# Will this change to a Trainium2 kernel pass its check?

The kernel runs 3 model parts in a row (stable3, qwenmoe, mobilellm) on the 8 cores of one Trainium2 chip. It is written with Tile and Bass and kept as a source tree under src/, which a build step joins into one file. The check builds it, runs it in the instruction-level simulator with the race detector on, and compares the outputs with a reference. The source before the change passes.

## The change

~~~diff
--- a/src/mobilellm/attend.py
+++ b/src/mobilellm/attend.py
@@ -88,6 +88,7 @@
     a = dve.inc(nc.vector.tensor_copy(out=pt[:], in_=ps[:96, 0:256].rearrange("p (s r) -> p s r", s=2)[:, :, 0:108]))
     pe.wait(nc.scalar, spread)
     b = act.inc(nc.scalar.copy(out=mem["pn"][:], in_=mem.bank[PN][:SEQ, 0:108]))
+    nc.scalar.preload_act_table(ACT.Silu)
     return a, b
 def mix(kit, shown):
     nc, mem, stream = kit.nc, kit.mem, kit.stream
--- a/src/mobilellm/out.py
+++ b/src/mobilellm/out.py
@@ -2,7 +2,7 @@
 from src.common.lines import section
 from src.mobilellm.config import ROWS_MINE, SEQ, TILES
 OUT, SUM = 3, 4
-def run(kit):
+def run(kit, upto):
     nc, mem, stream = kit.nc, kit.mem, kit.stream
     pe, dve, freed = (kit.lines[n] for n in ("pe", "dve", "freed"))
     x2, pay, sq = mem["x2"], mem["pay"], mem["sq4"]
@@ -13,6 +13,8 @@
             for k in range(TILES):
                 mm = nc.tensor.matmul(mem.bank[OUT][:rows, 64 * i:64 * i + 48], lhsT=w[:, k, first:first + rows], rhs=mix[:, k],
                                       start=k == 0, stop=k == TILES - 1)
+                if i == k == 0:
+                    stream.issue(upto, hold=(pe, pe.inc(mm)))
         stream.free(mm, "mo_o")
         freed.wait(nc.vector, stream.count_of("mo_o"))
         for i, (first, rows) in enumerate(ROWS_MINE):
--- a/src/qwenmoe/layer.py
+++ b/src/qwenmoe/layer.py
@@ -25,23 +25,18 @@
                 sec.ends(line, count, mem.bank[b])
         for t in (mem["gain2"], mem["tab16"], mem.bank[7]):
             sec.ends(lines["act"], lines["act"].total, t)
-def rest_begin(kit):
+def rest(kit, experts):
     mem, freed = kit.mem, kit.lines["freed"]
-    with section(kit, "qw_rest_begin") as sec:
-        down.seed(kit, DOWN_B, B)
-        down.matmuls(kit, "b", DOWN_B, B, experts=(0, 1))
-        for name in ("hid2", "place", "y0"):
-            sec.ends(freed, freed.total, mem[name])
-        for b in DOWN_B:
-            sec.ends(freed, freed.total, mem.bank[b])
-def rest_end(kit):
-    mem = kit.mem
-    with section(kit, "qw_rest_end") as sec:
-        done = down.matmuls(kit, "b", DOWN_B, B, experts=(2, 3))
-        counts = down.store(kit, "b", DOWN_B, B, done, mem["part2"], 1152)
+    with section(kit, f"qw_rest{experts[0]}") as sec:
+        if 0 in experts:
+            down.seed(kit, DOWN_B, B)
+        done = down.matmuls(kit, "b", DOWN_B, B, experts=experts)
+        tensors = [mem["hid2"], *(mem.bank[b] for b in DOWN_B)] + [mem["place"], mem["y0"]] * (0 in experts)
+        counts = {freed: freed.total}
+        if 3 in experts:
+            counts = down.store(kit, "b", DOWN_B, B, done, mem["part2"], 1152)
+            tensors.append(mem["part2"])
         for line, count in counts.items():
-            for name in ("hid2", "part2"):
-                sec.ends(line, count, mem[name])
-            for b in DOWN_B:
-                sec.ends(line, count, mem.bank[b])
+            for t in tensors:
+                sec.ends(line, count, t)
 
--- a/src/schedule.py
+++ b/src/schedule.py
@@ -17,8 +17,8 @@
 def loads(ins):
     b = qwenmoe_config.loads_down(ins, "b", qwenmoe_config.B)
     return (stable3_config.loads(ins) + qwenmoe_config.loads_in(ins) + qwenmoe_config.loads_down(ins, "a", qwenmoe_config.A)
-            + stable3_rest.loads(ins) + mobilellm_config.loads_project(ins) + mobilellm_config.loads_past(ins, "k") + b[:2]
-            + mobilellm_config.loads_past(ins, "v") + b[2:] + mobilellm_config.loads_out(ins) + mobilellm_config.loads_mlp(ins))
+            + stable3_rest.loads(ins) + mobilellm_config.loads_project(ins) + mobilellm_config.loads_past(ins, "k") + b[:1]
+            + mobilellm_config.loads_past(ins, "v") + b[1:3] + mobilellm_config.loads_out(ins) + b[3:] + mobilellm_config.loads_mlp(ins))
 def run(tc, ins, outs):
     kit = Kit(tc, ins, outs)
     mem = kit.mem = Arena(kit.nc)
@@ -36,23 +36,24 @@
     vectors.spread(kit)
     head.run(kit)
     x.at("h2").slots_to_all(mem["ht2"], mem["h2t"])
-    qwenmoe.run(kit, "qw_down_b1")
+    qwenmoe.run(kit, "qw_down_b0")
     x.at("y1 parts").features_to_owners(mem["gotf"], mem["part2"], MINE, hold=True)
     stable3_rest.run(kit)
     x.at("row parts").rows_to_owners((mem["got2"], mem["part2"], 0, 1152), (mem["got_o"], mem["part_o"], 0, 512))
 def third_layer(kit, mem, x):
     nc, outs = kit.nc, kit.outs
-    project.run(kit, "mo_down")
+    project.run(kit, "mo_up")
     x.at("qkv parts").sequences_to_owners(mem["gq"], mem["pq"])
     keys.run(kit)
-    qwenmoe.rest_begin(kit)
+    qwenmoe.rest(kit, (0,))
     attend.run(kit)
     x.at("mix").slots_to_all(mem["mt_all"], mem["mt"])
-    qwenmoe.rest_end(kit)
+    qwenmoe.rest(kit, (1, 2))
     outputs.rows(kit, "y1a", "got2", 0, 3, 384, 5)
     outputs.rows(kit, "y0r", "got_o", 0, 1, 512, 6)
-    out.run(kit)
+    out.run(kit, "mo_down")
     x.at("h4").mine_to_all(mem["h4a"], mem["h4b"], mem["pay"], mem["ss_row"], mem["ss_all"])
+    qwenmoe.rest(kit, (3,))
     mlp.run(kit)
     x.at("rest parts").rows_to_owners((mem["got2"], mem["part2"], 1152, 2048))
     x.at("rows").to_rank0(row_pieces(mem["out0"], mem["y0"], 4, 512) + row_pieces(mem["out0"], mem["y0r"], 1, 512, 2048)
~~~

## Review

The diff splits the qwenmoe rest work into three parts around attend, out and the h4 exchange, and moves loads qw_down_b. The diff edits src/schedule.py: in what order do the loads and the third layer stand before the change, and what surrounds them?

~~~text
$ cat -n src/schedule.py | sed -n '1,75p'
1	from concourse.engine_type import EngineType
2	from src.common import consts, outputs, vectors
3	from src.common.arena import Arena
4	from src.common.exchange import Exchange, mine_pieces, row_pieces
5	from src.common.kit import Kit
6	from src.common.lines import Line
7	from src.common.stream import Stream
8	from src.mobilellm import attend, finish, keys, mlp, out, project
9	from src.mobilellm import config as mobilellm_config
10	from src.mobilellm.config import MINE
11	from src.qwenmoe import config as qwenmoe_config
12	from src.qwenmoe import head
13	from src.qwenmoe import layer as qwenmoe
14	from src.stable3 import config as stable3_config
15	from src.stable3 import layer as stable3
16	from src.stable3 import rest as stable3_rest
17	def loads(ins):
18	    b = qwenmoe_config.loads_down(ins, "b", qwenmoe_config.B)
19	    return (stable3_config.loads(ins) + qwenmoe_config.loads_in(ins) + qwenmoe_config.loads_down(ins, "a", qwenmoe_config.A)
20	            + stable3_rest.loads(ins) + mobilellm_config.loads_project(ins) + mobilellm_config.loads_past(ins, "k") + b[:2]
21	            + mobilellm_config.loads_past(ins, "v") + b[2:] + mobilellm_config.loads_out(ins) + mobilellm_config.loads_mlp(ins))
22	def run(tc, ins, outs):
23	    kit = Kit(tc, ins, outs)
24	    mem = kit.mem = Arena(kit.nc)
25	    kit.lines = {name: Line(tc, name) for name in ("xin", "tab", "vin", "small", "place", "pe", "act", "dve", "pool")}
26	    with mem.stack, tc.manual_schedule(engines={EngineType.Pool, EngineType.SP}), Exchange(kit) as x:
27	        kit.stream = Stream(kit, loads(ins))
28	        consts.embed(kit)
29	        first_layer(kit, mem, x)
30	        second_layer(kit, mem, x)
31	        third_layer(kit, mem, x)
32	def first_layer(kit, mem, x):
33	    stable3.run(kit, "qw_up31")
34	    x.at("y0 parts").rows_to_owners((mem["got1"], mem["part1"], 0, 2048))
35	def second_layer(kit, mem, x):
36	    vectors.spread(kit)
37	    head.run(kit)
38	    x.at("h2").slots_to_all(mem["ht2"], mem["h2t"])
39	    qwenmoe.run(kit, "qw_down_b1")
40	    x.at("y1 parts").features_to_owners(mem["gotf"], mem["part2"], MINE, hold=True)
41	    stable3_rest.run(kit)
42	    x.at("row parts").rows_to_owners((mem["got2"], mem["part2"], 0, 1152), (mem["got_o"], mem["part_o"], 0, 512))
43	def third_layer(kit, mem, x):
44	    nc, outs = kit.nc, kit.outs
45	    project.run(kit, "mo_down")
46	    x.at("qkv parts").sequences_to_owners(mem["gq"], mem["pq"])
47	    keys.run(kit)
48	    qwenmoe.rest_begin(kit)
49	    attend.run(kit)
50	    x.at("mix").slots_to_all(mem["mt_all"], mem["mt"])
51	    qwenmoe.rest_end(kit)
52	    outputs.rows(kit, "y1a", "got2", 0, 3, 384, 5)
53	    outputs.rows(kit, "y0r", "got_o", 0, 1, 512, 6)
54	    out.run(kit)
55	    x.at("h4").mine_to_all(mem["h4a"], mem["h4b"], mem["pay"], mem["ss_row"], mem["ss_all"])
56	    mlp.run(kit)
57	    x.at("rest parts").rows_to_owners((mem["got2"], mem["part2"], 1152, 2048))
58	    x.at("rows").to_rank0(row_pieces(mem["out0"], mem["y0"], 4, 512) + row_pieces(mem["out0"], mem["y0r"], 1, 512, 2048)
59	                          + row_pieces(mem["out1"], mem["y1a"], 3, 384))
60	    x.at("mlp parts").features_to_owners(mem["got4"], mem["part4"], MINE)
61	    nc.sync.dma_start(out=outs[0][:, :], in_=mem["out0"][:])
62	    nc.sync.dma_start(out=outs[1][:, 0:1152], in_=mem["out1"][:])
63	    outputs.rows(kit, "y1b", "got2", 1152, 2, 448, 6)
64	    x.at("rest rows").to_rank0(row_pieces(mem["out1b"], mem["y1b"], 2, 448))
65	    finish.run(kit)
66	    x.at("y2 rows").to_rank0(mine_pieces(mem["out2"], mem["y2"], MINE))
67	    nc.sync.dma_start(out=outs[1][:, 1152:], in_=mem["out1b"][:])
68	    nc.sync.dma_start(out=outs[2][:, :], in_=mem["out2"][:])
~~~

The lines showed loads of b[:2] between mobilellm past k and v, b[2:] after them, then loads_out and loads_mlp; rest_end at line 51 stands ahead of outputs.rows and out.run. src/schedule.py line 7 imports Stream from src.common.stream, which the diff's stream.issue call uses. How does Stream place each load, what does issue wait on, and how do free and hold count?

~~~text
$ cat -n src/common/stream.py | sed -n '1,80p'
1	from dataclasses import dataclass, field
2	from src.common.arena import RING, size_of
3	from src.common.kit import BF16
4	from src.common.lines import Line
5	SEMS = 16
6	@dataclass
7	class Load:
8	    name: str
9	    shape: list
10	    pieces: object
11	    tensor: object = None
12	    ready: int = 0
13	    line: object = None
14	    after: int = -1
15	    dmas: list = field(default_factory=list)
16	class Stream:
17	    def __init__(self, kit, loads):
18	        self.kit, self.loads, self.issued, self.released = kit, loads, 0, 0
19	        self.by_name = {ld.name: ld for ld in loads}
20	        self.lines = [Line(kit.tc, f"load{i}") for i in range(SEMS)]
21	        for line in self.lines:
22	            kit.lines[line.name] = line
23	        self.freed = kit.lines["freed"] = Line(kit.tc, "freed")
24	        self.plan()
25	    def plan(self):
26	        at, spans, counts = 0, [], [0] * SEMS
27	        for i, ld in enumerate(self.loads):
28	            n = size_of(ld.shape, BF16)
29	            if at + n > RING:
30	                at = 0
31	            ld.tensor = self.kit.mem.put(f"w{i}", ld.shape, BF16, self.kit.mem.ring_at + at)
32	            ld.after = max([i - SEMS] + [k for k, (a, b) in enumerate(spans) if a < at + n and at < b])
33	            spans.append((at, at + n))
34	            at += n
35	            ld.line, ld.dmas = self.lines[i % SEMS], ld.pieces(ld.tensor)
36	            counts[i % SEMS] += 16 * len(ld.dmas)
37	            ld.ready = counts[i % SEMS]
38	        for i in range(1, len(self.loads)):
39	            self.loads[i].after = max(self.loads[i].after, self.loads[i - 1].after)
40	    def issue(self, upto, hold=None):
41	        sync = self.kit.nc.sync
42	        if hold:
43	            hold[0].wait(sync, hold[1])
44	        last = self.loads.index(self.by_name[upto])
45	        while self.issued <= last:
46	            ld = self.loads[self.issued]
47	            if ld.after >= 0:
48	                self.freed.wait(sync, ld.after + 1)
49	            for dst, src in ld.dmas:
50	                count = ld.line.inc(sync.dma_start(out=dst, in_=src), 16)
51	            assert count == ld.ready
52	            self.issued += 1
53	    def wait(self, engine, name):
54	        ld = self.by_name[name]
55	        ld.line.wait(engine, ld.ready)
56	        return ld.tensor
57	    def free(self, inst, name):
58	        assert self.loads[self.released].name == name, (name, self.loads[self.released].name)
59	        self.released += 1
60	        self.freed.inc(inst)
61	    def count_of(self, name):
62	        return self.loads.index(self.by_name[name]) + 1
63	    def begin(self):
64	        self.first = self.released, self.issued
65	    def ends(self, sec):
66	        for i in range(self.first[0], self.released):
67	            sec.ends(self.freed, i + 1, self.loads[i].tensor)
68	        for ld in self.loads[max(self.released, self.first[1]):self.issued]:
69	            sec.ends(ld.line, ld.ready, ld.tensor)
~~~

Stream.free asserts the load order, plan lays loads in a ring of RING bytes with after, and issue lets nc.sync wait on freed at ld.after + 1; hold adds one wait. Line 2 names src.common.arena for RING. Which tensors share bytes and banks with part2, hid2, place and y0?

~~~text
$ cat -n src/common/arena.py | sed -n '1,80p'
1	from contextlib import ExitStack
2	from src.common.consts import WIDTH
3	from src.common.kit import BF16, F32
4	FIXED = {
5	    "tab32": ([128, WIDTH], F32), "tab16": ([128, WIDTH], BF16), "place": ([128, 4, 96], BF16), "minus_half": ([128, 12], F32),
6	    "stat": ([128, 64], F32), "x_all": ([96, 2560], BF16), "vec_in": ([10, 512], BF16), "rows": ([4, 864], BF16), "gates_in": ([96, 3], BF16), "vec1f": ([128, 2, 20], F32),
7	    "hid1": ([128, 7, 96], BF16), "y0": ([128, 512], BF16), "gain2": ([128, 512], BF16), "gates": ([128, 3, 96], F32),
8	    "hid2": ([128, 12, 96], BF16), "part2": ([96, 2048], BF16), "part_o": ([96, 512], BF16),
9	    "got2": ([96, 2048], BF16), "got_o": ([96, 512], BF16), "y1a": ([96, 384], BF16), "y1b": ([64, 448], BF16), "y0r": ([32, 512], BF16),
10	    "xt": ([128, 2, 48], BF16), "xg": ([128, 2, 48], BF16), "sq3": ([128, 2, 48], F32), "ga": ([128, 2], F32), "turn": ([128, 128], BF16),
11	    "gm": ([128, 2], F32), "qk": ([128, 384], BF16), "v_new": ([32, 384], BF16), "qt": ([128, 3, 4, 6], BF16),
12	    "p": ([108, 193], F32), "pb": ([108, 193], BF16), "pt": ([96, 2, 108], BF16), "dg": ([108, 108], BF16), "pn": ([6, 108], BF16),
13	    "mt": ([128, 9, 6], BF16), "mt_all": ([128, 8, 54], BF16), "x2": ([128, 2, 48], F32), "sq4": ([128, 2, 48], F32), "pay": ([128, 2, 48], BF16),
14	    "ss_row": ([1, 48], F32), "ss_all": ([8, 48], F32), "h4a": ([128, 8, 48], BF16), "h4b": ([128, 48], BF16), "rdiag": ([48, 48], F32),
15	    "r4": ([128, 48], F32), "gate4": ([128, 144], F32), "up4": ([128, 144], F32), "silu4": ([128, 144], F32), "hid4": ([128, 3, 48], BF16),
16	    "part4": ([48, 1152], BF16), "got4": ([48, 8, 144], BF16), "y2": ([48, 144], BF16), "out2": ([48, 1152], BF16),
17	    "got1": ([96, 2048], BF16), "ht2": ([128, 8, 192], BF16), "gotf": ([48, 8, 144], BF16), "gq": ([48, 1922], BF16),
18	    "out0": ([96, 2560], BF16), "out1": ([96, 1152], BF16), "out1b": ([96, 896], BF16),
19	}
20	ZONES = {
21	    "low": {
22	        "z1": (0, [96, 2560], BF16), "ht1": (5120, [128, 20, 96], BF16), "silu1": (8960, [128, 672], F32), "part1": (11648, [96, 2048], BF16),
23	        "kt": (0, [128, 18, 194], BF16), "sparse": (7008, [128, 18 * 134], BF16), "pq": (11840, [48, 1922], BF16), 
24	    },
25	    "high": {
26	        "h2": (0, [128, 512], BF16), "h2t": (1024, [128, 16, 12], BF16), "turn_parts": (1408, [128, 2, 128], F32), "sq2": (2432, [128, 512], F32),
27	        "place32": (4480, [128, 4, 96], F32),
28	        "silu2": (0, [128, 2, 288], F32), "tmp2": (2304, [128, 288], F32),
29	    },
30	}
31	RING = 112 * 1024
32	def size_of(shape, dtype):
33	    n = 4 if dtype == F32 else 2
34	    for d in shape[1:]:
35	        n *= d
36	    return -(-n // 32) * 32
37	class Arena:
38	    def __init__(self, nc):
39	        self.nc, self.stack, self.t = nc, ExitStack(), {}
40	        self.start = -(-nc.sbuf_base // 32) * 32
41	        at = 0
42	        for name, (shape, dtype) in FIXED.items():
43	            self.put(name, shape, dtype, at)
44	            at += size_of(shape, dtype)
45	        for uses in ZONES.values():
46	            for name, (offset, shape, dtype) in uses.items():
47	                self.put(name, shape, dtype, at + offset)
48	            at += max(offset + size_of(shape, dtype) for offset, shape, dtype in uses.values())
49	        self.ring_at = at
50	        self.total = at + RING
51	        self.fence = self.stack.enter_context(nc.sbuf_tensor("arena", [128, self.total // 2], BF16))
52	        self.bank = [self.stack.enter_context(nc.psum_tensor(f"bank{i}", [128, 512], F32)) for i in range(8)]
53	    def put(self, name, shape, dtype, at):
54	        self.t[name] = self.nc.alloc_sbuf_tensor_at(name, shape, dtype, offset=self.start + at)
55	        return self.t[name]
56	    def __getitem__(self, name):
57	        return self.t[name]
~~~

FIXED gives hid2, part2, got2, place and y0 own offsets, so they do not overlay one another in SBUF; PSUM banks are shared by number. The hazards are bank sharing of DOWN_B with attend or out, part2 columns, freed order and SP queue order. The diff calls down.seed, down.matmuls and down.store: which experts, start and stop flags, waits and loads do they use?

~~~text
$ cat -n src/qwenmoe/down.py | sed -n '1,60p'
1	from src.qwenmoe.config import EXPERTS, HID
2	def pieces(cols):
3	    out = []
4	    for i, (first, width) in enumerate(cols):
5	        a = first
6	        while a < first + width:
7	            end = min(first + width, (a // 512 + 1) * 512)
8	            out.append((i, a - first, a // 512, a % 512, end - a))
9	            a = end
10	    return out
11	def seed(kit, banks, cols):
12	    nc, mem = kit.nc, kit.mem
13	    seen = set()
14	    for i, at, n, src, width in pieces(cols):
15	        nc.tensor.matmul(mem.bank[banks[i]][:96, at:at + width], lhsT=mem["place"][:, n, :], rhs=mem["y0"][:, src:src + width],
16	                         start=i not in seen, stop=False, skip_group_check=True)
17	        seen.add(i)
18	def matmuls(kit, part, banks, cols, hid_ready=None, experts=range(EXPERTS)):
19	    nc, mem, pe, stream = kit.nc, kit.mem, kit.lines["pe"], kit.stream
20	    base, done = cols[0][0], []
21	    for e in experts:
22	        load = f"qw_down_{part}{e}"
23	        w = stream.wait(nc.tensor, load)
24	        if hid_ready:
25	            kit.lines["dve"].wait(nc.tensor, hid_ready[e])
26	        last = e == EXPERTS - 1
27	        order = [(m, i) for i in range(len(cols)) for m in range(3)] if last else [(m, i) for m in range(3) for i in range(len(cols))]
28	        for m, i in order:
29	            first, width = cols[i]
30	            mm = nc.tensor.matmul(mem.bank[banks[i]][:96, 0:width], lhsT=mem["hid2"][:HID[m], 3 * e + m, :],
31	                                  rhs=w[:HID[m], m, first - base:first - base + width], start=False, stop=last and m == 2, skip_group_check=True)
32	            if last and m == 2 and i < len(cols) - 1:
33	                done.append(pe.inc(mm))
34	        stream.free(mm, load)
35	    return done
36	def store(kit, part, banks, cols, done, dst, at):
37	    nc, mem = kit.nc, kit.mem
38	    base = cols[0][0]
39	    counts = {}
40	    for i, (first, width) in enumerate(cols):
41	        eng, line, op = ((nc.vector, kit.lines["dve"], nc.vector.tensor_copy), (nc.scalar, kit.lines["act"], nc.scalar.copy))[i % 2]
42	        if i < len(cols) - 1:
43	            kit.lines["pe"].wait(eng, done[i])
44	        else:
45	            kit.lines["freed"].wait(eng, kit.stream.count_of(f"qw_down_{part}3"))
46	        a = at + first - base
47	        counts[line] = line.inc(op(out=dst[:, a:a + width], in_=mem.bank[banks[i]][:96, 0:width]))
48	    return counts
~~~

The same diff hunks name DOWN_B, B and bank numbers, and the third layer's other parts name their own. The list of bank constants and bank accesses in src/ is needed: which banks does DOWN_B use?

~~~text
$ grep -rnE '^[A-Z_0-9, ]+ = |bank\[|outputs\.rows|def loads_down' src
src/qwenmoe/down.py:15:        nc.tensor.matmul(mem.bank[banks[i]][:96, at:at + width], lhsT=mem["place"][:, n, :], rhs=mem["y0"][:, src:src + width],
src/qwenmoe/down.py:30:            mm = nc.tensor.matmul(mem.bank[banks[i]][:96, 0:width], lhsT=mem["hid2"][:HID[m], 3 * e + m, :],
src/qwenmoe/down.py:47:        counts[line] = line.inc(op(out=dst[:, a:a + width], in_=mem.bank[banks[i]][:96, 0:width]))
src/qwenmoe/experts.py:16:                        mm = nc.tensor.matmul(mem.bank[bank][:rows, 96 * m:96 * m + 96], lhsT=w[:, c % STEP, at:at + rows],
src/qwenmoe/experts.py:25:    g, u = mem.bank[GATE[e % 2]], mem.bank[UP[e % 2]]
src/qwenmoe/config.py:2:D, F = 2048, 352
src/qwenmoe/config.py:3:EXPERTS = 4
src/qwenmoe/config.py:4:J = 2
src/qwenmoe/config.py:5:TILES = 16
src/qwenmoe/config.py:6:CHUNKS = TILES // J
src/qwenmoe/config.py:7:HID = [128, 128, 96]
src/qwenmoe/config.py:8:GATE, UP = (0, 2), (1, 3)
src/qwenmoe/config.py:9:HALVES = 2
src/qwenmoe/config.py:10:STEP = CHUNKS // HALVES
src/qwenmoe/config.py:11:A = [(0, 384), (384, 384), (768, 384)]
src/qwenmoe/config.py:12:B = [(1152, 448), (1600, 448)]
src/qwenmoe/config.py:13:DOWN_A, DOWN_B = (4, 5, 6), (5, 6)
src/qwenmoe/config.py:25:def loads_down(ins, part, cols):
src/qwenmoe/layer.py:25:                sec.ends(line, count, mem.bank[b])
src/qwenmoe/layer.py:26:        for t in (mem["gain2"], mem["tab16"], mem.bank[7]):
src/qwenmoe/layer.py:36:            sec.ends(freed, freed.total, mem.bank[b])
src/qwenmoe/layer.py:46:                sec.ends(line, count, mem.bank[b])
src/qwenmoe/head.py:3:FOLD, SUM, FLIP = (0, 1), 2, (3, 4)
src/qwenmoe/head.py:13:                mm = nc.tensor.matmul(mem.bank[b][32 * n:32 * n + 32, 0:256], lhsT=kit.c16["fold12"][:96, :], rhs=mem["got1"][:, at:at + 256],
src/qwenmoe/head.py:17:        left = dve.inc(nc.vector.tensor_copy(out=y0[:, 0:256], in_=mem.bank[FOLD[0]][:, 0:256]))
src/qwenmoe/head.py:19:        right = act.inc(nc.scalar.copy(out=y0[:, 256:512], in_=mem.bank[FOLD[1]][:, 0:256]))
src/qwenmoe/head.py:24:        summed = pe.inc(nc.tensor.matmul(mem.bank[SUM][:, 0:1], lhsT=kit.c32["same32"], rhs=st[:, 40:41], start=True, stop=True))
src/qwenmoe/head.py:26:        var = dve.inc(nc.vector.tensor_scalar(out=st[:, 41:42], in0=mem.bank[SUM][:, 0:1], scalar1=1.0 / 2048, scalar2=1e-6, op0=ALU.mult, op1=ALU.add))
src/qwenmoe/head.py:34:            ps = mem.bank[b][:].bitcast(BF16)
src/qwenmoe/head.py:42:            src = mem.bank[FLIP[half]][:].bitcast(BF16)[:, 0:256].rearrange("p (j n t) -> p j n t", j=2, n=4)[:, :, :, 0:12]
src/qwenmoe/head.py:50:                sec.ends(line, count, mem.bank[b])
src/stable3/down.py:5:        nc.tensor.matmul(mem.bank[b][:96, :], lhsT=kit.c16["eighth"][:96, 0:96], rhs=mem["x_all"][:, 512 * n:512 * n + 512],
src/stable3/down.py:16:            mm = nc.tensor.matmul(mem.bank[b][:96, :], lhsT=mem["hid1"][:HID[i], i, :], rhs=w[:HID[i], i % 2, 512 * n:512 * n + 512],
src/stable3/down.py:31:        line.inc(op(out=mem["part1"][:, 512 * n:512 * n + 512], in_=mem.bank[b][:96, :]))
src/stable3/norm.py:9:    ps = mem.bank[VEC][:].bitcast(BF16)
src/stable3/norm.py:39:        ps = mem.bank[FLIP[c % 4]][:].bitcast(BF16)
src/stable3/config.py:2:D, F = 2560, 864
src/stable3/config.py:3:CHUNKS, J = 5, 4
src/stable3/config.py:4:TILES = CHUNKS * J
src/stable3/config.py:5:HID = [128] * 6 + [96]
(153 lines in all)
~~~

The list shows DOWN_B = (5, 6) in src/qwenmoe/config.py line 13, and src/qwenmoe/down.py accumulates over experts with start only in seed and stop only at expert 3. The outputs.rows calls for y1a and y0r in src/schedule.py pass 5 and 6 and now fall between experts (1, 2) and (3). What does outputs.rows do with its last argument: a bank, written with start, in which columns and partitions?

~~~text
$ cat -n src/common/outputs.py | sed -n '1,40p'
1	from src.common.lines import section
2	def rows(kit, name, got, first, blocks, width, bank):
3	    nc, mem, pe, dve = kit.nc, kit.mem, kit.lines["pe"], kit.lines["dve"]
4	    with section(kit, f"rows_{name}") as sec:
5	        ps = mem.bank[bank]
6	        for n in range(blocks):
7	            at = first + width * n
8	            mm = nc.tensor.matmul(ps[32 * n:32 * n + 32, 0:width], lhsT=kit.c16["fold12"][:96, :], rhs=mem[got][:, at:at + width],
9	                                  start=True, stop=True, tile_position=(0, 32 * n))
10	        pe.wait(nc.vector, pe.inc(mm))
11	        done = dve.inc(nc.vector.tensor_copy(out=mem[name][:], in_=ps[:32 * blocks, 0:width]))
12	        for t in (mem[name], mem[got], mem["tab16"], ps):
13	            sec.ends(dve, done, t)
~~~

outputs.rows writes its bank argument with start=True, without skip_group_check, then nc.vector copies it: banks 5 and 6 are hit while expert 3 is still owed there. The ring order and SP queue stay open. From Load in src/common/stream.py and issue in the diff: which loads, shapes and issue calls does src/ hold?

~~~text
$ grep -rnE 'Load\(|stream\.issue|def loads|^(D, F|CHUNKS|TILES|STEP|SEQ|HEADS|COLS|ROWS|MINE|OWN|PAST|KEYS|HID|J|REST)[A-Z_, ]* = ' src
src/qwenmoe/config.py:2:D, F = 2048, 352
src/qwenmoe/config.py:4:J = 2
src/qwenmoe/config.py:5:TILES = 16
src/qwenmoe/config.py:6:CHUNKS = TILES // J
src/qwenmoe/config.py:7:HID = [128, 128, 96]
src/qwenmoe/config.py:10:STEP = CHUNKS // HALVES
src/qwenmoe/config.py:16:def loads_in(ins):
src/qwenmoe/config.py:23:                out.append(Load(f"qw_{name}{e}{h}", [128, STEP, J * F], lambda t, src=src: [(t[:], src)]))
src/qwenmoe/config.py:25:def loads_down(ins, part, cols):
src/qwenmoe/config.py:34:        out.append(Load(f"qw_down_{part}{e}", [128, 3, end - first], pieces))
src/qwenmoe/layer.py:10:        kit.stream.issue(upto)
src/stable3/config.py:2:D, F = 2560, 864
src/stable3/config.py:3:CHUNKS, J = 5, 4
src/stable3/config.py:4:TILES = CHUNKS * J
src/stable3/config.py:5:HID = [128] * 6 + [96]
src/stable3/config.py:12:def loads(ins):
src/stable3/config.py:17:            out.append(Load(f"st_{name}{c}", [128, J * F], lambda t, w=w: [(t[:], w)]))
src/stable3/config.py:21:        out.append(Load(f"st_down{d}", [128, PER_LOAD, MAIN], lambda t, src=src: [(t[:], src)]))
src/stable3/config.py:22:    out.append(Load("st_down3", [96, 1, MAIN], lambda t: [(t[:, 0, :], wd[768:864, 0:MAIN])]))
src/stable3/layer.py:15:        kit.stream.issue("st_down3")
src/stable3/layer.py:27:        kit.stream.issue(upto)
src/stable3/rest.py:6:def loads(ins):
src/stable3/rest.py:9:    return [Load("st_rest", [128, 7, 512], lambda t: [(t[:, 0:6, :], src), (t[:96, 6, :], wd[768:864, MAIN:])])]
src/mobilellm/config.py:3:SEQ, GROUPS, HEADS, E = 6, 6, 3, 64
src/mobilellm/config.py:6:KEYS = 193
src/mobilellm/config.py:8:TILES = 9
src/mobilellm/config.py:9:HID = 3
src/mobilellm/config.py:10:ROWS_MINE = [(0, 128), (128, 16)]
src/mobilellm/config.py:15:def loads_project(ins):
src/mobilellm/config.py:24:    return [Load("mo_qkv", [128, 2, 1920], pieces)]
src/mobilellm/config.py:25:def loads_past(ins, name):
src/mobilellm/config.py:27:    return [Load(f"mo_{name}", [96, 36, 128], lambda t: [(t[:], src)])]
src/mobilellm/config.py:28:def loads_out(ins):
src/mobilellm/config.py:30:    return [Load("mo_o", [128, TILES, MINE], lambda t: [(t[:], src)])]
src/mobilellm/config.py:31:def loads_mlp(ins):
src/mobilellm/config.py:36:        out.append(Load(f"mo_{name}", [128, TILES, 384], lambda t, main=main, rest=rest: [(t[:, 0:8, :], main), (t[:, 8, :], rest)]))
src/mobilellm/config.py:38:    return out + [Load("mo_down", [128, HID, D], lambda t: [(t[:], wd)])]
src/mobilellm/project.py:15:        stream.issue(upto, hold=(pe, folded))
src/schedule.py:17:def loads(ins):
~~~

The bank hazard stays: outputs.rows opens banks 5 and 6 with start=True and no skip_group_check between experts 2 and 3. The flag skip_group_check appears at src/qwenmoe/down.py line 16. Does lib/concourse check a start on a bank whose group is still open, and where does it raise or warn?

~~~text
$ grep -rnE 'skip_group_check|pending_group|accumulation group|zero region|group_check' lib/concourse
(library or docs, not printed)
~~~

The list of loads showed every load and issue call: the ring order reaches the mo_v, mo_o, mo_{name} and mo_down names from mobilellm config. Whether a group check exists stays undecided in the library's Python files. Lines.py is imported by out.py in the diff: how are a section's ends recorded?

~~~text
$ cat -n src/common/lines.py | sed -n '1,60p'
1	from contextlib import contextmanager
2	class Line:
3	    def __init__(self, tc, name):
4	        self.sem = tc.alloc_semaphore(name)
5	        self.name = name
6	        self.total = 0
7	        self.entry = 0
8	    def inc(self, inst, n=1):
9	        inst.then_inc(self.sem, n)
10	        self.total += n
11	        return self.total
12	    def wait(self, engine, count):
13	        engine.wait_ge(self.sem, max(0, count - self.entry))
14	class Section:
15	    def __init__(self):
16	        self.done = {}
17	    def ends(self, line, count, *tensors):
18	        self.done.setdefault((line.sem, count - line.entry), []).extend(t[:] for t in tensors)
19	@contextmanager
20	def section(kit, name):
21	    for line in kit.lines.values():
22	        line.entry = line.total
23	    kit.stream.begin()
24	    sec = Section()
25	    with kit.tc.tile_critical(name=name, done=sec.done):
26	        yield sec
27	        kit.stream.ends(sec)
28	        for line in kit.lines.values():
29	            if line.total > line.entry:
30	                sec.done.setdefault((line.sem, line.total - line.entry), [])
~~~

The section lines decide whether the bank 5 and 6 copies are ordered before expert 3. Out.py, edited by the diff, stands on PE and DVE between outputs.rows and rest((3,)): does some matmul there wait on a later dve count?

~~~text
$ cat -n src/mobilellm/out.py | sed -n '1,50p'
1	from src.common.kit import ALU
2	from src.common.lines import section
3	from src.mobilellm.config import ROWS_MINE, SEQ, TILES
4	OUT, SUM = 3, 4
5	def run(kit):
6	    nc, mem, stream = kit.nc, kit.mem, kit.stream
7	    pe, dve, freed = (kit.lines[n] for n in ("pe", "dve", "freed"))
8	    x2, pay, sq = mem["x2"], mem["pay"], mem["sq4"]
9	    mix = mem["mt_all"][:].rearrange("p r (k b) -> p k r b", b=SEQ)
10	    with section(kit, "mo_out") as sec:
11	        w = stream.wait(nc.tensor, "mo_o")
12	        for i, (first, rows) in enumerate(ROWS_MINE):
13	            for k in range(TILES):
14	                mm = nc.tensor.matmul(mem.bank[OUT][:rows, 64 * i:64 * i + 48], lhsT=w[:, k, first:first + rows], rhs=mix[:, k],
15	                                      start=k == 0, stop=k == TILES - 1)
16	        stream.free(mm, "mo_o")
17	        freed.wait(nc.vector, stream.count_of("mo_o"))
18	        for i, (first, rows) in enumerate(ROWS_MINE):
19	            op = nc.vector.tensor_tensor(out=x2[:rows, i, :], in0=mem.bank[OUT][:rows, 64 * i:64 * i + 48], in1=mem["xt"][:rows, i, :], op=ALU.add)
20	        dve.wait(nc.vector, dve.inc(op))
21	        for i, (first, rows) in enumerate(ROWS_MINE):
22	            op = nc.vector.tensor_tensor(out=sq[:rows, i, :], in0=x2[:rows, i, :], in1=x2[:rows, i, :], op=ALU.mult)
23	        squared = dve.inc(op)
24	        for i, (first, rows) in enumerate(ROWS_MINE):
25	            op = nc.vector.tensor_scalar(out=pay[:rows, i, :], in0=x2[:rows, i, :], scalar1=mem["gm"][:rows, i:i + 1], scalar2=None, op0=ALU.mult)
26	        dve.inc(op)
27	        dve.wait(nc.tensor, squared)
28	        for i, (first, rows) in enumerate(ROWS_MINE):
29	            mm = nc.tensor.matmul(mem.bank[SUM][0:1, 0:48], lhsT=kit.c32["ones"][:rows, 0:1], rhs=sq[:rows, i, :], start=i == 0, stop=i == 1)
30	        pe.wait(nc.vector, pe.inc(mm))
31	        done = dve.inc(nc.vector.tensor_copy(out=mem["ss_row"][:], in_=mem.bank[SUM][0:1, 0:48]))
32	        for name in ("mt_all", "xt", "x2", "pay", "sq4", "gm", "ss_row", "tab32"):
33	            sec.ends(dve, done, mem[name])
34	        for b in (OUT, SUM):
35	            sec.ends(dve, done, mem.bank[b])
~~~

The diff adds nc.scalar.preload_act_table(ACT.Silu) to attend.py. In the file up to line 80: is ACT imported there, and which banks does attend use?

~~~text
$ cat -n src/mobilellm/attend.py | sed -n '1,80p'
1	from src.common.kit import ACT, ALU, AX, BF16, F32
2	from src.common.lines import section
3	from src.common.warm import warm
4	from src.mobilellm.config import E, KEYS, NEW, PAIRS, PITCH, SEQ
5	QK, V, SS, FLIP, ROT, SCORES, MIX, PN = (0, 3), 1, 2, 4, 7, 0, 2, 1
6	def queries(kit):
7	    nc, mem = kit.nc, kit.mem
8	    pe, act, dve, pool = (kit.lines[n] for n in ("pe", "act", "dve", "pool"))
9	    gq, st, qk = mem["gq"], mem["stat"], mem["qk"]
10	    fold = kit.c16["fold6"][:48, 0:32]
11	    folded = []
12	    for half, b in enumerate(QK):
13	        for c in range(4):
14	            at = 384 * c + 192 * half
15	            mm = nc.tensor.matmul(mem.bank[b][32 * c:32 * c + 32, 0:192], lhsT=fold, rhs=gq[:, at:at + 192], start=True, stop=True,
16	                                  tile_position=(0, 32 * c))
17	        folded.append(pe.inc(mm))
18	    squares = gq[:, 1920:1922].bitcast(F32)
19	    nc.tensor.matmul(mem.bank[SS][:32, 0:1], lhsT=kit.c32["fold6"][:48, 0:32], rhs=squares, start=True, stop=True)
20	    summed = pe.inc(nc.tensor.matmul(mem.bank[SS][:108, 1:2], lhsT=kit.c32["rows18"][:48, :], rhs=squares, start=True, stop=True))
21	    v_folded = pe.inc(nc.tensor.matmul(mem.bank[V][0:32, 0:384], lhsT=fold, rhs=gq[:, 1536:1920], start=True, stop=True))
22	    pe.wait(nc.vector, folded[0])
23	    left = dve.inc(nc.vector.tensor_copy(out=qk[:, 0:192], in_=mem.bank[QK[0]][:, 0:192]))
24	    pe.wait(nc.scalar, folded[1])
25	    right = act.inc(nc.scalar.copy(out=qk[:, 192:384], in_=mem.bank[QK[1]][:, 0:192]))
26	    pe.wait(nc.vector, summed)
27	    nc.vector.tensor_scalar(out=st[:32, 44:45], in0=mem.bank[SS][:32, 0:1], scalar1=1.0 / 1152, scalar2=1e-6, op0=ALU.mult, op1=ALU.add)
28	    var = dve.inc(nc.vector.tensor_scalar(out=st[:108, 45:46], in0=mem.bank[SS][:108, 1:2], scalar1=1.0 / 1152, scalar2=1e-6, op0=ALU.mult, op1=ALU.add))
29	    dve.wait(nc.gpsimd, var)
30	    nc.gpsimd.tensor_tensor(out=st[:108, 47:48], in0=st[:108, 45:46], in1=mem["minus_half"][:108, 0:1], op=ALU.pow)
31	    rstd = pool.inc(nc.gpsimd.tensor_tensor(out=st[:32, 46:47], in0=st[:32, 44:45], in1=mem["minus_half"][:32, 0:1], op=ALU.pow))
32	    dve.wait(nc.tensor, left)
33	    ps = mem.bank[FLIP][:].bitcast(BF16)
34	    for j in range(3):
35	        if j == 1:
36	            act.wait(nc.tensor, right)
37	        op = nc.tensor.transpose(ps[:, 128 * j:128 * j + 128], qk[:, 128 * j:128 * j + 128], kit.c16["ident"])
38	    pe.wait(nc.vector, pe.inc(op))
39	    flipped = dve.inc(nc.vector.tensor_copy(out=mem["qt"][:], in_=ps[:, 0:384].rearrange("p (j c b) -> p j c b", j=3, c=4)[:, :, :, 0:SEQ]))
40	    dve.wait(nc.tensor, flipped)
41	    turned = pe.inc(nc.tensor.matmul(mem.bank[ROT][:, 0:72], lhsT=mem["turn"][:], rhs=mem["qt"][:].rearrange("p j c b -> p (j c b)"), start=True, stop=True))
42	    rot = mem.bank[ROT][:, 0:72].rearrange("p (j c b) -> p j c b", j=3, c=4)
43	    out = []
44	    for g, (eng, line, copy) in enumerate(((nc.vector, dve, nc.vector.tensor_copy), (nc.scalar, act, nc.scalar.copy))):
45	        pe.wait(eng, turned)
46	        rows = slice(64 * g, 64 * g + 64)
47	        dst = mem["sparse"][rows].rearrange("p (b m w) -> p b m w", b=SEQ, m=3)[:, :, :, 3 * g:3 * g + 3]
48	        copy(out=dst, in_=rot[rows, :, 0:3, :].rearrange("p h m b -> p b m h"))
49	        new = mem["kt"][rows].rearrange("p (b m) s -> p b m s", b=SEQ)[:, :, :, NEW]
50	        out.append((line, line.inc(copy(out=new, in_=rot[rows, :, 3, :].rearrange("p m b -> p b m")))))
51	    pool.wait(nc.vector, rstd)
52	    scale = dve.inc(nc.vector.tensor_scalar(out=st[:108, 48:49], in0=st[:108, 47:48], scalar1=0.125, scalar2=None, op0=ALU.mult))
53	    pool.wait(nc.scalar, rstd)
54	    pe.wait(nc.scalar, v_folded)
55	    act.inc(nc.scalar.activation(out=mem["v_new"][:], in_=mem.bank[V][0:32, 0:384], func=ACT.Copy, scale=st[0:32, 46:47]))
56	    return out, scale
57	def softmax(kit, ready, scale):
58	    nc, mem = kit.nc, kit.mem
59	    pe, act, dve = (kit.lines[n] for n in ("pe", "act", "dve"))
60	    st, p, pb, pt = mem["stat"], mem["p"], mem["pb"], mem["pt"]
61	    for line, count in ready:
62	        line.wait(nc.tensor, count)
63	    sc = mem.bank[SCORES]
64	    for i in range(PAIRS):
65	        mm = nc.tensor.matmul(sc[:, 0:KEYS], lhsT=mem["sparse"][:, 128 * i:128 * i + 128], rhs=mem["kt"][:, i, 0:KEYS], start=i == 0, stop=i == PAIRS - 1)
66	    scored = pe.inc(mm)
67	    warm(kit, ROT, 5)
68	    pe.wait(nc.vector, scored)
69	    dve.wait(nc.vector, scale)
70	    dve.wait(nc.vector, dve.inc(nc.vector.tensor_scalar(out=sc[:108, NEW:NEW + 1], in0=sc[:108, NEW:NEW + 1], scalar1=st[:108, 47:48], scalar2=None, op0=ALU.mult)))
71	    dve.wait(nc.vector, dve.inc(nc.vector.reduce_max(out=st[:108, 49:50], in_=sc[:108, 0:KEYS], axis=AX.X)))
72	    low = dve.inc(nc.vector.tensor_scalar(out=st[:108, 50:51], in0=st[:108, 49:50], scalar1=st[:108, 48:49], scalar2=-1.0, op0=ALU.mult, op1=ALU.mult))
73	    dve.wait(nc.scalar, low)
74	    raised = act.inc(nc.scalar.activation(out=p[:], in_=sc[:108, 0:KEYS], func=ACT.Exp, bias=st[:108, 50:51], scale=st[:108, 48:49], accum_out=st[:108, 51:52]))
75	    act.wait(nc.vector, raised)
76	    dve.wait(nc.vector, dve.inc(nc.vector.reciprocal(out=st[:108, 52:53], in_=st[:108, 51:52])))
77	    scaled = dve.inc(nc.vector.tensor_scalar(out=pb[:], in0=p[:], scalar1=st[:108, 52:53], scalar2=None, op0=ALU.mult))
78	    diag = dve.inc(nc.vector.tensor_scalar(out=mem["dg"][:], in0=kit.c16["ident"][:108, 0:108], scalar1=p[:, NEW:NEW + 1], scalar2=st[:108, 52:53],
79	                                           op0=ALU.mult, op1=ALU.mult))
80	    dve.wait(nc.tensor, scaled)
~~~

ACT is imported; attend's banks are 0, 3, 1, 2, 4 and 7, not 5 or 6. Lines 23 to 27 of out.py make PE wait for squared, a DVE count after the outputs.rows copies. Left undecided: does docs/ say what start=True does to a bank with an open sum, and whether that is refused?

~~~text
$ grep -rnE 'start=(True|False)|pending|accumulation group|skip_group' docs
(library or docs, not printed)
~~~

The psum page, docs/trainium-docs/memories/02-psum.md lines 124 to 173, says that start=True clears the written bits, not the data, of its whole 2 KiB bank on every 32-partition quadrant that the output touches. It says too that the simulator's group check, for a matmul without skip_group_check=True, raises on start=True if a group is open in the same bank and quadrant, and that with the check skipped a group whose bits another group's start=True clears gives wrong numbers and no error. Does the check report wrong values in the third layer's part2 columns?

## Verdict

1. The change moves expert 3 of the second down projection behind outputs.rows, out.run and the h4 exchange. 2. down.py lines 15-16 start the sums in DOWN_B = (5, 6) (config.py line 13); line 31 adds with start=False. Before, rest_end stored both banks before outputs.rows (schedule.py lines 51-53). 3. Now outputs.rows("y1a", bank 5) and ("y0r", bank 6) run with start=True (outputs.py lines 8-9) while the sums still lack expert 3. Bank 5 loses partitions 0-95, columns 0:384, and its columns 384:448 have their bits cleared, so expert 3 overwrites them; bank 6 loses partitions 0-31. Expert 3 adds onto y1a and y0r, store writes that to part2 from 1152, and y1b is wrong. 4. Race: both copies precede squared on DVE and PE waits for squared (out.py lines 23-27), so expert 3 comes after them; closed. 5. Ring: the free order b0, mo_v, b1, b2, mo_o, b3 equals the load order, so no block is seen (stream.py lines 27-39, 58); the bodies of keys and mlp were not read, so this is likely. 6. Attend's banks are 0, 1, 2, 3, 4, 7 (attend.py line 5); closed. 7. Open: the group check could raise at outputs.rows if skipped matmuls open groups; weighed as less likely, because skip_group_check is set on every down matmul.

Forecast: wrong values.

## The check

~~~text
tile_stack_stable3_qwenmoe_mobilellm.py: 30 modules, 1298 lines
Relative error of output 0 in the simulator: 3.066e-03
Relative error of output 1 in the simulator: 9.771e-01
Relative error of output 2 in the simulator: 6.289e-03
E   AssertionError: relative error 9.770622e-01 > 2e-2 in output 1
E   assert 0.9770621897636605 < 0.02
1 failed
~~~

## Finding the cause

Output 1 alone is off, with relative error 9.771e-01, and part2 columns from 1152 feed y1b. One possible cure is other banks for the two rows copies. Attend.py line 5 names banks 0, 1, 2, 3, 4 and 7: which banks does its end record, and with which counts?

~~~text
$ cat -n src/mobilellm/attend.py | sed -n '80,140p'
80	    dve.wait(nc.tensor, scaled)
81	    ps = mem.bank[FLIP][:].bitcast(BF16)
82	    for s in range(2):
83	        op = nc.tensor.transpose(ps[:96, 128 * s:128 * s + 108], pb[:, (NEW + 1) * s:(NEW + 1) * s + 96], kit.c16["ident"][:108, 0:108])
84	    flipped = pe.inc(op)
85	    dve.wait(nc.tensor, diag)
86	    spread = pe.inc(nc.tensor.matmul(mem.bank[PN][:SEQ, 0:108], lhsT=kit.c16["own6"][:108, :], rhs=mem["dg"][:], start=True, stop=True))
87	    pe.wait(nc.vector, flipped)
88	    a = dve.inc(nc.vector.tensor_copy(out=pt[:], in_=ps[:96, 0:256].rearrange("p (s r) -> p s r", s=2)[:, :, 0:108]))
89	    pe.wait(nc.scalar, spread)
90	    b = act.inc(nc.scalar.copy(out=mem["pn"][:], in_=mem.bank[PN][:SEQ, 0:108]))
91	    nc.scalar.preload_act_table(ACT.Silu)
92	    return a, b
93	def mix(kit, shown):
94	    nc, mem, stream = kit.nc, kit.mem, kit.stream
95	    dve, act, pe = kit.lines["dve"], kit.lines["act"], kit.lines["pe"]
96	    v = stream.wait(nc.tensor, "mo_v")
97	    dve.wait(nc.tensor, shown[0])
98	    ps = mem.bank[MIX]
99	    for i in range(PAIRS):
100	        for g in range(2):
101	            for s in range(2):
102	                nc.tensor.matmul(ps[64 * g:64 * g + 64, 3 * i:3 * i + 3], lhsT=v[:, 2 * i + g, E * s:E * s + E],
103	                                 rhs=mem["pt"][:, s, 6 * i + 3 * g:6 * i + 3 * g + 3], start=i == 0 and s == 0, stop=False,
104	                                 skip_group_check=True, tile_position=(0, 64 * g))
105	    act.wait(nc.tensor, shown[1])
106	    pn = mem["pn"][:].rearrange("c (b g h) -> c g b h", b=SEQ, g=6)
107	    cols = ps[:, 0:54].rearrange("p (b m h) -> p m b h", b=SEQ, m=3)
108	    for n in range(6):
109	        m, g = divmod(n, 2)
110	        mm = nc.tensor.matmul(cols[64 * g:64 * g + 64, m], lhsT=mem["v_new"][:SEQ, E * n:E * n + E], rhs=pn[:, n], start=False, stop=n >= 4,
111	                              skip_group_check=True, tile_position=(0, 64 * g))
112	    stream.free(mm, "mo_v")
113	    cols = ps[:, 0:54].rearrange("p (b m h) -> p m h b", b=SEQ, m=3)
114	    tiles = mem["mt"][:].rearrange("p (m k) b -> p m k b", m=3)
115	    out = []
116	    for g, (eng, line, copy) in enumerate(((nc.vector, dve, nc.vector.tensor_copy), (nc.scalar, act, nc.scalar.copy))):
117	        kit.lines["freed"].wait(eng, stream.count_of("mo_v"))
118	        here, there = slice(64 * g, 64 * g + 64), slice(64 - 64 * g, 128 - 64 * g)
119	        copy(out=tiles[here, :, g:g + 2, :], in_=cols[here, :, 0:3:2, :])
120	        out.append((line, line.inc(copy(out=tiles[there, :, 2 * g, :], in_=cols[here, :, 1, :]))))
121	    return out
122	def run(kit):
123	    mem = kit.mem
124	    with section(kit, "mo_attend") as sec:
125	        ready, scale = queries(kit)
126	        shown = softmax(kit, ready, scale)
127	        for line, done in mix(kit, shown):
128	            for name in ("gq", "stat", "qk", "v_new", "qt", "turn", "sparse", "kt", "p", "pb", "pt", "dg", "pn", "mt", "gain2", "tab16", "tab32", "minus_half"):
129	                sec.ends(line, done, mem[name])
130	            for b in (0, 1, 2, 3, 4, 7):
131	                sec.ends(line, done, mem.bank[b])
~~~

The two rows copies need banks that nothing holds open between attend and the mlp. Out.py uses banks 3 and 4 by its line 4. Which banks do the mobilellm files name, mlp, keys, finish and project among them?

~~~text
$ grep -rnE '^[A-Z_, ]+ = .*[0-9]|bank\[|mem\.bank|warm\(' src/mobilellm
src/mobilellm/config.py:2:D, MINE = 1152, 144
src/mobilellm/config.py:3:SEQ, GROUPS, HEADS, E = 6, 6, 3, 64
src/mobilellm/config.py:4:PAIRS = SEQ * GROUPS // 2
src/mobilellm/config.py:5:PITCH = 134
src/mobilellm/config.py:6:KEYS = 193
src/mobilellm/config.py:7:NEW = 96
src/mobilellm/config.py:8:TILES = 9
src/mobilellm/config.py:9:HID = 3
src/mobilellm/config.py:10:ROWS_MINE = [(0, 128), (128, 16)]
src/mobilellm/config.py:11:PROJECT = (0, 1, 2, 3, 4)
src/mobilellm/config.py:12:XT, SQ = 7, 7
src/mobilellm/config.py:13:SPARE = 4
src/mobilellm/config.py:14:KEY_FLIP = (0, 1)
src/mobilellm/mlp.py:5:GATE, UP, SUM, SCALE, DOWN = 0, 1, 2, 3, (4, 7, 2)
src/mobilellm/mlp.py:9:    total = pe.inc(nc.tensor.matmul(mem.bank[SUM][:48, 0:1], lhsT=mem["ss_all"][:], rhs=kit.c32["ones"][:8, 0:1], start=True, stop=True))
src/mobilellm/mlp.py:11:    var = dve.inc(nc.vector.tensor_scalar(out=st[:48, 50:51], in0=mem.bank[SUM][:48, 0:1], scalar1=1.0 / D, scalar2=1e-6, op0=ALU.mult, op1=ALU.add))
src/mobilellm/mlp.py:27:                    mm = nc.tensor.matmul(mem.bank[b][:, 48 * m:48 * m + 48], lhsT=w[:, k, 128 * m:128 * m + 128], rhs=h,
src/mobilellm/mlp.py:32:                spread = pe.inc(nc.tensor.matmul(mem.bank[SCALE][:, 0:48], lhsT=kit.c32["ones"][:48, :], rhs=mem["rdiag"][:], start=True, stop=True))
src/mobilellm/mlp.py:34:        dve.wait(nc.vector, dve.inc(nc.vector.tensor_copy(out=mem["r4"][:], in_=mem.bank[SCALE][:, 0:48])))
src/mobilellm/mlp.py:39:            scaled.append(dve.inc(nc.vector.tensor_tensor(out=out, in0=mem.bank[b][:, 0:144].rearrange("p (m t) -> p m t", m=HID), in1=r3, op=ALU.mult)))
src/mobilellm/mlp.py:45:        warm(kit, SPARE, 4)
src/mobilellm/mlp.py:51:                mm = nc.tensor.matmul(mem.bank[b][:48, 0:384], lhsT=mem["hid4"][:, m, :], rhs=w[:, m, 384 * c:384 * c + 384], start=m == 0, stop=m == HID - 1)
src/mobilellm/mlp.py:60:            line.inc(copy(out=mem["part4"][:, 384 * c:384 * c + 384], in_=mem.bank[DOWN[c]][:48, 0:384]))
src/mobilellm/mlp.py:65:                sec.ends(line, line.total, mem.bank[b])
src/mobilellm/project.py:12:                mm = nc.tensor.matmul(mem.bank[XT][:rows, 64 * i:64 * i + 48], lhsT=got[:, r, first:first + rows], rhs=kit.c16["ident"][:48, 0:48],
src/mobilellm/project.py:18:            copied = nc.vector.tensor_copy(out=xt[:rows, i, :], in_=mem.bank[XT][:rows, 64 * i:64 * i + 48])
src/mobilellm/project.py:26:        warm(kit, SPARE, 3)
src/mobilellm/project.py:34:                    mm = nc.tensor.matmul(mem.bank[SQ][:48, 0:1], lhsT=sq[:rows, i, :], rhs=kit.c32["ones"][:rows, 0:1], start=i == 0, stop=i == 1)
src/mobilellm/project.py:40:                mm = nc.tensor.matmul(mem.bank[b][:48, 0:384], lhsT=xg[:rows, i, :], rhs=rhs, start=i == 0, stop=i == 1)
src/mobilellm/project.py:47:                nc.vector.tensor_copy(out=pq[:, 1920:1922].bitcast(F32), in_=mem.bank[SQ][:48, 0:1])
src/mobilellm/project.py:53:            last = op(out=pq[:, 384 * c:384 * c + 384], in_=mem.bank[b][:48, 0:384])
src/mobilellm/project.py:60:                sec.ends(line, line.total, mem.bank[b])
src/mobilellm/finish.py:3:SUM = 0
src/mobilellm/finish.py:8:            nc.tensor.matmul(mem.bank[SUM][:48, first:first + rows], lhsT=mem["x2"][:rows, i, :], rhs=kit.c32["ident"][:rows, 0:rows],
src/mobilellm/finish.py:11:            mm = nc.tensor.matmul(mem.bank[SUM][:48, 0:144], lhsT=kit.c16["ident"][:48, 0:48], rhs=mem["got4"][:, r, :], start=False, stop=r == 7,
src/mobilellm/finish.py:14:        done = dve.inc(nc.vector.tensor_copy(out=mem["y2"][:], in_=mem.bank[SUM][:48, 0:144]))
src/mobilellm/finish.py:17:        sec.ends(dve, done, mem.bank[SUM])
src/mobilellm/attend.py:5:QK, V, SS, FLIP, ROT, SCORES, MIX, PN = (0, 3), 1, 2, 4, 7, 0, 2, 1
src/mobilellm/attend.py:15:            mm = nc.tensor.matmul(mem.bank[b][32 * c:32 * c + 32, 0:192], lhsT=fold, rhs=gq[:, at:at + 192], start=True, stop=True,
src/mobilellm/attend.py:19:    nc.tensor.matmul(mem.bank[SS][:32, 0:1], lhsT=kit.c32["fold6"][:48, 0:32], rhs=squares, start=True, stop=True)
(65 lines in all)
~~~

Shared helpers may touch these banks as well. The warm helper is called in attend.py line 67 with bank 7. Which lines in src/common touch a bank, and does a warm matmul write outside the bank that it is given?

~~~text
$ grep -rnE 'bank|def warm|matmul' src/common
src/common/warm.py:1:def warm(kit, bank, count):
src/common/warm.py:3:        kit.nc.tensor.matmul(kit.mem.bank[bank][:], lhsT=kit.c16["ident"], rhs=kit.mem["gain2"][:], start=True, stop=True)
src/common/outputs.py:2:def rows(kit, name, got, first, blocks, width, bank):
src/common/outputs.py:5:        ps = mem.bank[bank]
src/common/outputs.py:8:            mm = nc.tensor.matmul(ps[32 * n:32 * n + 32, 0:width], lhsT=kit.c16["fold12"][:96, :], rhs=mem[got][:, at:at + width],
src/common/arena.py:52:        self.bank = [self.stack.enter_context(nc.psum_tensor(f"bank{i}", [128, 512], F32)) for i in range(8)]
src/common/vectors.py:23:    rows, c16, c32, bank = mem["rows"], kit.c16, kit.c32, mem.bank
src/common/vectors.py:26:        first = pe.inc(nc.tensor.matmul(bank[SPREAD][:], lhsT=c16["spread4"][:4, :], rhs=rows[0:4, 0:512], start=True, stop=True))
src/common/vectors.py:31:                nc.tensor.matmul(bank[TURN][:n, 64 + 2 * v + i:65 + 2 * v + i], lhsT=rows[0:1, at:at + n], rhs=one, start=True, stop=True)
src/common/vectors.py:32:        second = pe.inc(nc.tensor.matmul(bank[TURN][:, 0:64], lhsT=c16["ones"][0:1, :], rhs=rows[0:1, 800:864], start=True, stop=True))
src/common/vectors.py:34:            mm = nc.tensor.matmul(bank[GATES][:, 96 * e:96 * e + 96], lhsT=mem["gates_in"][:, e:e + 1].broadcast_to([96, 128]),
src/common/vectors.py:38:        act.inc(nc.scalar.copy(out=mem["gain2"][:], in_=bank[SPREAD][:]))
src/common/vectors.py:42:            angle = bank[TURN][:, 32 * k:32 * k + 32].rearrange("p (o f) -> p o f", o=1).broadcast_to([128, 4, 32])
src/common/vectors.py:48:                nc.vector.tensor_copy(out=mem[name][:n, i:i + 1], in_=bank[TURN][:n, 64 + 2 * v + i:65 + 2 * v + i])
src/common/vectors.py:52:        act.inc(nc.scalar.copy(out=mem["gates"][:].rearrange("p e t -> p (e t)"), in_=bank[GATES][:, 0:288]))
src/common/vectors.py:59:                sec.ends(line, line.total, bank[b])
~~~

Attend.py lines 130 to 131 record the end of banks 0, 1, 2, 3, 4 and 7; mlp.py line 5 uses bank 0 and bank 7 only from the h4 exchange on; warm writes the one bank it is given. So banks 0 and 7 lie free between attend and mlp. Does output 1 agree with the reference once the two rows copies move there?

The message names output 1 with relative error 9.771e-01. The second down projection sums in banks 5 and 6 (DOWN_B), opened by down.seed and completed by expert 3. The change puts rest((3,)) behind outputs.rows for y1a in bank 5 and y0r in bank 6. Their matmuls (outputs.py lines 8-9) use start=True: they replace the seed and the sums of experts 0 to 2 on partitions 0-95, columns 0:384 of bank 5 and on partitions 0-31 of bank 6, and clear the written bits of columns 384:448 of bank 5. Expert 3, with start=False, adds onto y1a and y0r or overwrites; down.store puts this in part2 from column 1152, from which y1b and output 1 follow. Before the change store ran before outputs.rows.

~~~diff
--- a/src/schedule.py
+++ b/src/schedule.py
@@ -49,8 +49,8 @@
     attend.run(kit)
     x.at("mix").slots_to_all(mem["mt_all"], mem["mt"])
     qwenmoe.rest(kit, (1, 2))
-    outputs.rows(kit, "y1a", "got2", 0, 3, 384, 5)
-    outputs.rows(kit, "y0r", "got_o", 0, 1, 512, 6)
+    outputs.rows(kit, "y1a", "got2", 0, 3, 384, 0)
+    outputs.rows(kit, "y0r", "got_o", 0, 1, 512, 7)
     out.run(kit, "mo_down")
     x.at("h4").mine_to_all(mem["h4a"], mem["h4b"], mem["pay"], mem["ss_row"], mem["ss_all"])
     qwenmoe.rest(kit, (3,))
~~~

The check likely passes: banks 5 and 6 keep their sums until expert 3, output 1 falls to the level of the other two, well below 2e-2, and outputs 0 and 2 stay at 3.066e-03 and 6.289e-03.

~~~text
tile_stack_stable3_qwenmoe_mobilellm.py: 30 modules, 1298 lines
Relative error of output 0 in the simulator: 3.066e-03
Relative error of output 1 in the simulator: 4.716e-03
Relative error of output 2 in the simulator: 6.289e-03
1 passed
~~~

## Why

In src/qwenmoe/down.py, seed opens the part b sums in banks 5 and 6 (DOWN_B), and the matmuls of all four experts add with start=False. The change put rest((3,)) behind two outputs.rows calls in src/schedule.py, whose matmuls wrote y1a into bank 5 and y0r into bank 6 with start=True while expert 3 was still owed. Expert 3 then finished partly replaced sums, and store copied them to part2 from column 1152, which feeds y1b and output 1. The first run gave 9.771e-01 in output 1; moving only these two calls to banks 0 and 7 gave 4.716e-03 and passed. The runs do not separate bank 5's share from bank 6's. Here the part b sums held where work between seed and store used other banks, and failed where outputs.rows wrote banks 5 and 6 in between.

Read before the verdict: src/schedule.py:1-75, src/common/stream.py:1-80, src/common/arena.py:1-80, src/qwenmoe/down.py:1-60, src/common/outputs.py:1-40, src/common/lines.py:1-60, src/mobilellm/out.py:1-50, src/mobilellm/attend.py:1-80.
